# Will this change to a Trainium2 kernel pass its check?

The kernel runs 3 model parts in a row (falcon3, mt5d, qwen306) on the 8 cores of one Trainium2 chip. It is written with Tile and Bass and kept as a source tree under src/, which a build step joins into one file. The check builds it, runs it in the instruction-level simulator with the race detector on, and compares the outputs with a reference. The source before the change passes.

## The change

~~~diff
--- a/src/common/arena.py
+++ b/src/common/arena.py
@@ -2,7 +2,7 @@
 from concourse import mybir
 from src.common.steps import WHEN
 from src.common.types import P
-LIMIT = 187 * 1024
+LIMIT = 188 * 1024
 BANK = 2048
 ALIGN = 32
 class Buf:
--- a/src/falcon3/down.py
+++ b/src/falcon3/down.py
@@ -1,10 +1,10 @@
 from src.common import dense
 from src.common.types import ALU, BF, F32, P, X
-from src.falcon3.config import BLOCKS, CHUNKS, FIRST, NEXT_CHUNKS, TOKENS
+from src.falcon3.config import BLOCKS, CHUNKS, FIRST, NEXT_CHUNKS
 def chain_part(k):
     a = k.arena
     ps = k.ps(0, [P, NEXT_CHUNKS, FIRST], F32)
-    hids = [x[:, 0:FIRST] for x in dense.chunks(a["f.hid"])]
+    hids = [x[:, 0:FIRST] for x in dense.chunks(a["f.hid0"])]
     for m in range(NEXT_CHUNKS):
         dense.turned(k, ps[:, m, :], a["f.w_dn"], hids, m * P)
     k.nc.vector.tensor_copy(a["f.partC"][:], ps[:])
@@ -14,43 +14,42 @@
     total = k.temp([P, NEXT_CHUNKS, FIRST], F32, "total")
     nc.vector.tensor_reduce(out=total[:], in_=a["f.partsC"][:].rearrange("p r c n -> p c n r"), axis=X, op=ALU.add)
     nc.vector.tensor_add(out, total[:], a["f.x1s0"][:, 0:NEXT_CHUNKS, 0:FIRST])
-def parts(k, first, last):
+def parts(k, block):
     nc, a = k.nc, k.arena
-    hids = dense.chunks(a["f.hid"])
-    for c in range(first, last, 2):
-        ps = k.ps(1, [P, 2, TOKENS], F32)
-        for i in range(2):
+    hids = dense.chunks(a[f"f.hid{block}"])
+    for c in range(0, CHUNKS, 4):
+        ps = k.ps(1, [P, 4, 128], F32)
+        for i in range(4):
             dense.turned(k, ps[:, i, :], a["f.w_dn"], hids, (c + i) * P)
-            yield 1.1, 0
-        out = a["f.part"][:, c : c + 2, :]
-        if c % 4:
+            yield 0.6, 0
+        out = a[f"f.part{block}"][:, c : c + 4, :]
+        if c % 8:
             nc.vector.tensor_copy(out, ps[:])
         else:
             nc.scalar.copy(out, ps[:])
         yield 0, 0.1
-def share(k):
-    yield "parts"
-    k.ex.later(k.ex.scatter, "f.parts", "f.part")
+    yield f"parts{block}"
+    k.ex.later(k.ex.scatter, f"f.parts{block}", f"f.part{block}")
     while k.ex.waiting:
         yield 0, 0.5
-def total(k):
-    nc, a = k.nc, k.arena
-    ps = k.ps(1, [P, 2, TOKENS], F32)
+def total(k, block):
+    nc, a, (lo, hi) = k.nc, k.arena, BLOCKS[block]
+    ps = k.ps(1, [P, 2, 128], F32)
     for r in range(8):
-        nc.tensor.matmul(ps[:], lhsT=k.c.ident[:], rhs=a["f.parts"][:, r], start=r == 0, stop=r == 7)
-    nc.vector.tensor_add(a["f.x2b"][:], ps[:], a["f.x1T"][:])
-    yield "total"
-    k.ex.later(k.ex.gather, "f.x2s", "f.x2b")
-    yield 2.2, 0.1
+        nc.tensor.matmul(ps[:], lhsT=k.c.ident[:], rhs=a[f"f.parts{block}"][:, r], start=r == 0, stop=r == 7)
+    nc.vector.tensor_add(a[f"f.x2b{block}"][:], ps[:], a["f.x1T"][:, :, lo:hi])
+    yield f"total{block}"
+    k.ex.later(k.ex.gather, f"f.x2s{block}", f"f.x2b{block}")
+    yield 1.2, 0.1
     while k.ex.waiting:
         yield 0, 0.5
 def output(k, block):
     nc, a, (lo, hi) = k.nc, k.arena, BLOCKS[block]
-    x2 = a["f.x2s"][:].rearrange("p r c n -> p (r c) n")
+    x2 = a[f"f.x2s{block}"][:].rearrange("p r c n -> p (r c) n")
     for half in range(2):
         ps = k.ps(1, [P, 8, P], BF)
         for c in range(8):
-            nc.tensor.transpose(ps[:, c, :], x2[:, 8 * half + c, lo:hi], k.c.ident[:])
+            nc.tensor.transpose(ps[:, c, :], x2[:, 8 * half + c, :], k.c.ident[:])
         out = a[f"f.y{block}"][:, 1024 * half : 1024 * half + 1024].rearrange("t (c e) -> t c e", c=8)
         if half:
             nc.vector.tensor_copy(out, ps[:])
--- a/src/falcon3/mlp.py
+++ b/src/falcon3/mlp.py
@@ -1,10 +1,13 @@
 from src.common import dense, gated
 from src.common.types import F32, P
-from src.falcon3.config import TOKENS
-def chunk(k, j, wide):
-    a, (i, at) = k.arena, divmod(j, 2)
-    ps = k.ps(j % 2, [P, 2, TOKENS], F32)
+from src.falcon3.config import BLOCKS
+def part(k, block, i, wide):
+    a, (lo, hi) = k.arena, BLOCKS[block]
+    ps = k.ps(block, [P, 4, hi - lo], F32)
     for g in range(2):
-        dense.turned(k, ps[:, g, :], a[f"f.gu{i}"][:, g], dense.chunks(a["f.h"]), at * P)
-    gated.silu(k, a["f.hid"][:, j : j + 1, :], ps[:], wide()[:], 1, TOKENS)
+        for j in range(2):
+            dense.turned(k, ps[:, 2 * g + j, :], a[f"f.gu{i}"][:, g], dense.chunks(a[f"f.h{block}"]), j * P)
+            yield 1.2, 0
+    gated.silu(k, a[f"f.hid{block}"][:, 2 * i : 2 * i + 2, :], ps[:], wide()[:], 2, hi - lo)
+    yield 0, 0.1
 
--- a/src/falcon3/plan.py
+++ b/src/falcon3/plan.py
@@ -11,6 +11,7 @@
     "falcon3_w_up": (None, EVERY),
     "falcon3_w_down": (EVERY, None),
 }
+GU_LAST, DN_LAST = "C2", "C3"
 def bufs():
     t = TOKENS
     return [
@@ -26,25 +27,25 @@
         Buf("f.w_q", (CHUNKS, 256), BF, "in", "qkv"),
         Buf("f.w_v", (CHUNKS, 256), BF, "in", "att"),
         Buf("f.w_o", (CHUNKS, 256), BF, "in", "wo"),
-        *(Buf(f"f.gu{i}", (2, CHUNKS, 256), BF, "in", f"gu{i}") for i in range(PARTS)),
-        Buf("f.w_dn", (HID_CHUNKS, WIDTH), BF, "in", "C2b"),
+        *(Buf(f"f.gu{i}", (2, CHUNKS, 256), BF, "in", GU_LAST) for i in range(PARTS)),
+        Buf("f.w_dn", (HID_CHUNKS, WIDTH), BF, "in", DN_LAST),
         Buf("f.kT", (2, t), BF, "qkv", "att"),
         Buf("f.qT", (2, t), BF, "qkv", "att"),
         Buf("f.v", (2, 256), BF, "att", "att"),
         *(Buf(f"f.mix{b}", (2, 128), BF, "att", "wo") for b in range(2)),
         *(Buf(f"f.mixes{b}", (CHUNKS, 128), BF, "in", "wo") for b in range(2)),
-        Buf("f.x1T", (2, t), F32, "wo", "C3"),
-        *(Buf(f"f.x1b{b}", (2, 128), BF, "wo", "gu0") for b in range(2)),
-        *(Buf(f"f.x1s{b}", (CHUNKS, 128), BF, "in", "gu0" if b else "C1") for b in range(2)),
-        Buf("f.sq", (CHUNKS, t), BF, "wo", "gu0"),
-        Buf("f.h", (CHUNKS, t), BF, "wo", "gu3"),
-        Buf("f.hid", (HID_CHUNKS, t), BF, "gu0", "C2b"),
+        Buf("f.x1T", (2, t), F32, "wo", "C4"),
+        *(Buf(f"f.x1b{b}", (2, 128), BF, "wo", "C3" if b else "gu1") for b in range(2)),
+        *(Buf(f"f.x1s{b}", (CHUNKS, 128), BF, "in", "C1") for b in range(2)),
+        *(Buf(f"f.sq{b}", (CHUNKS, 128), BF, "C0" if b else "wo", "C1" if b else "gu1") for b in range(2)),
+        *(Buf(f"f.h{b}", (CHUNKS, 128), BF, "C0" if b else "wo", GU_LAST if b else "gu3") for b in range(2)),
+        *(Buf(f"f.hid{b}", (HID_CHUNKS, 128), BF, "C0" if b else "gu0", DN_LAST) for b in range(2)),
         Buf("f.partC", (NEXT_CHUNKS, FIRST), BF, "C0", "C1"),
         Buf("f.partsC", (8, NEXT_CHUNKS, FIRST), BF, "in", "C1"),
-        Buf("f.part", (CHUNKS, t), BF, "C0", "C3"),
-        Buf("f.parts", (8, 2, t), BF, "gu2", "C3"),
-        Buf("f.x2b", (2, t), BF, "C1", "C5"),
-        Buf("f.x2s", (8, 2, t), BF, "C1", "end"),
+        *(Buf(f"f.part{b}", (CHUNKS, 128), BF, "C2" if b else "C0", "C4" if b else "C3") for b in range(2)),
+        *(Buf(f"f.parts{b}", (8, 2, 128), BF, "C0" if b else "wo", "C4" if b else "C3") for b in range(2)),
+        *(Buf(f"f.x2b{b}", (2, 128), BF, "C2", "C5") for b in range(2)),
+        *(Buf(f"f.x2s{b}", (8, 2, 128), BF, "C2" if b else "C0", "end") for b in range(2)),
         *(Buf(f"f.y{i}", (WIDTH,), BF, "C4", "end") for i in range(2)),
     ]
 def gate_up(part):
--- a/src/falcon3/wo.py
+++ b/src/falcon3/wo.py
@@ -12,11 +12,11 @@
     nc.vector.tensor_add(a["f.x1T"][:, :, lo:hi], ps[:], own)
     return sent
 def normalise(k, block):
-    nc, a, (lo, hi) = k.nc, k.arena, BLOCKS[block]
+    nc, a = k.nc, k.arena
     x, gain = a[f"f.x1s{block}"], gains.columns(k, "falcon3_g_m")
-    nc.scalar.activation(out=a["f.sq"][:, :, lo:hi], in_=x[:], func=ACT.Square)
+    nc.scalar.activation(out=a[f"f.sq{block}"][:], in_=x[:], func=ACT.Square)
     for c in range(CHUNKS):
-        nc.vector.tensor_scalar_mul(a["f.h"][:, c, lo:hi], x[:, c, :], gain[:, c : c + 1])
-def scales(k):
-    return norm.wide(k, 0, dense.chunks(k.arena["f.sq"]), WIDTH, "f", bufs=1)
+        nc.vector.tensor_scalar_mul(a[f"f.h{block}"][:, c, :], x[:, c, :], gain[:, c : c + 1])
+def scales(k, block):
+    return norm.wide(k, block, dense.chunks(k.arena[f"f.sq{block}"]), WIDTH, f"f{block}", bufs=1)
 
--- a/src/main.py
+++ b/src/main.py
@@ -1,5 +1,4 @@
 from contextlib import ExitStack
-from concourse import mybir
 from src import schedule
 from src.common import consts, gains
 from src.common.arena import Buf
@@ -8,8 +7,6 @@
 from src.falcon3 import plan as f_plan
 from src.mt5d import plan as m_plan
 from src.qwen306 import plan as q_plan
-E = mybir.EngineType
-BY_HAND = {E.PE, E.SP, E.Pool, E.Activation, E.DVE}
 def input_shard_spec():
     return {**f_plan.SHARDS, **m_plan.SHARDS, **q_plan.SHARDS}
 def all_bufs():
@@ -18,6 +15,5 @@
 def tile_stack_falcon3_mt5d_qwen306_kernel(tc, ins, outs):
     with ExitStack() as stack:
         k = Ctx(tc, ins, outs, stack, all_bufs(), [*f_plan.loads(), *m_plan.loads(), *q_plan.loads()])
-        with tc.manual_schedule(engines=BY_HAND):
-            schedule.run(k)
+        schedule.run(k)
 
--- a/src/mt5d/plan.py
+++ b/src/mt5d/plan.py
@@ -5,8 +5,8 @@
 from src.mt5d.config import CHUNKS, HID_CHUNKS, LANES, SOURCE, TOKENS
 HEADS = ("w_k", "w_q", "w_v", "w_ck", "w_cv", "w_cq")
 SHARDS = {"mt5d_w_gate": (None, EVERY), "mt5d_w_up": (None, EVERY), "mt5d_w_down": (EVERY, None)}
-EARLY, LATE = "wo", "gu0"
-GATES = ("C2", "C2b", "C3")
+EARLY, LATE = "wo", "C2b"
+GATES = ("C2", "C3", "C4")
 def bufs():
     out = [Buf(f"m.{w}", (CHUNKS, 128), BF, LATE if w == "w_cq" else EARLY, "C2" if w in ("w_ck", "w_cv") else "end") for w in HEADS]
     out += [
--- a/src/mt5d/selfattn.py
+++ b/src/mt5d/selfattn.py
@@ -6,7 +6,8 @@
     if lane == 0:
         return k.arena["m.x0"][:]
     lo, hi = LANES[lane]
-    return k.arena["f.x2s"][:, 0:3].rearrange("p r c n -> p (r c) n")[:, :, lo:hi]
+    block = lo // 128
+    return k.arena[f"f.x2s{block}"][:, 0:3].rearrange("p r c n -> p (r c) n")[:, :, lo - 128 * block : hi - 128 * block]
 def run(k, lane):
     nc, a, bank = k.nc, k.arena, ring(lane)
     lo, hi = LANES[lane]
--- a/src/qwen306/plan.py
+++ b/src/qwen306/plan.py
@@ -17,14 +17,14 @@
 PAIR_BYTES = 2 * CACHE * 2
 def bufs():
     return [
-        Buf("q.cache", (PAIRS + 1, 2 * CACHE), BF, "C0", "C5"),
-        *(Buf(f"q.k{i}", (2, BLOCKS, 128), BF, "C0", "C4", inside=("q.cache", PAIR_BYTES * (i + 1))) for i in range(PAIRS)),
-        *(Buf(f"q.kT{i}", (2, CACHE), BF, "C1", "C5", inside=("q.cache", PAIR_BYTES * i)) for i in range(PAIRS)),
-        Buf("q.v_past", (SEQS, BLOCKS, 128), BF, "C2b", "C5"),
-        Buf("q.w_q", (CHUNKS, 256), BF, "C2", "C4"),
-        Buf("q.w_k", (CHUNKS, 128), BF, "C2", "C4"),
-        Buf("q.w_v", (CHUNKS, 128), BF, "C2", "C4"),
-        Buf("q.w_o", (GROUP, 1024), BF, "C3", "C5"),
+        Buf("q.cache", (PAIRS + 1, 2 * CACHE), BF, "C2b", "C5"),
+        *(Buf(f"q.k{i}", (2, BLOCKS, 128), BF, "C2b", "C4", inside=("q.cache", PAIR_BYTES * (i + 1))) for i in range(PAIRS)),
+        *(Buf(f"q.kT{i}", (2, CACHE), BF, "C2b", "C5", inside=("q.cache", PAIR_BYTES * i)) for i in range(PAIRS)),
+        Buf("q.v_past", (SEQS, BLOCKS, 128), BF, "C4", "C5"),
+        Buf("q.w_q", (CHUNKS, 256), BF, "C3", "C4"),
+        Buf("q.w_k", (CHUNKS, 128), BF, "C3", "C4"),
+        Buf("q.w_v", (CHUNKS, 128), BF, "C3", "C4"),
+        Buf("q.w_o", (GROUP, 1024), BF, "C4", "C5"),
         Buf("q.w_gu", (2, CHUNKS, HID), BF, "C5", "C6"),
         Buf("q.w_dn", (HID_CHUNKS, 1024), BF, "C5", "C6"),
         Buf("q.same", (SEQS, ROWS), BF, "C1", "C5"),
@@ -62,12 +62,12 @@
     return [(dst[:, i], k.ins[f"qwen306_w_{x}"][:, :].rearrange("(c p) n -> p c n", p=128)) for i, x in enumerate(("gate", "up"))]
 def loads():
     return [
-        *(Load("C1", f"q.k{i}", key_pair(i)) for i in range(PAIRS)),
-        Load("C2", "q.w_k", rows("qwen306_w_k")),
-        Load("C2", "q.w_q", rows("qwen306_w_q")),
-        Load("C2", "q.w_v", rows("qwen306_w_v")),
-        Load("C2b", "q.v_past", cache("v_past")),
-        Load("C3", "q.w_o", rows("qwen306_w_o")),
+        *(Load("C2b", f"q.k{i}", key_pair(i)) for i in range(PAIRS)),
+        Load("C3", "q.w_k", rows("qwen306_w_k")),
+        Load("C3", "q.w_q", rows("qwen306_w_q")),
+        Load("C3", "q.w_v", rows("qwen306_w_v")),
+        Load("C4", "q.v_past", cache("v_past")),
+        Load("C4", "q.w_o", rows("qwen306_w_o")),
         Load("C5", "q.w_gu", gate_up),
         Load("C5", "q.w_dn", rows("qwen306_w_down")),
     ]
--- a/src/schedule.py
+++ b/src/schedule.py
@@ -1,3 +1,4 @@
+from concourse import mybir
 from src.common import gains, warm
 from src.common.fill import Fill, gate
 from src.falcon3 import attend as f_attend
@@ -6,7 +7,7 @@
 from src.falcon3 import mlp as f_mlp
 from src.falcon3 import qkv as f_qkv
 from src.falcon3 import wo as f_wo
-from src.falcon3.config import CHUNKS, PARTS
+from src.falcon3.config import PARTS
 from src.mt5d import cross as m_cross
 from src.mt5d import memory as m_memory
 from src.mt5d import mlp as m_mlp
@@ -18,7 +19,9 @@
 from src.qwen306 import keys as q_keys
 from src.qwen306 import mlp as q_mlp
 from src.qwen306 import qkv as q_qkv
-LATENCY = 4.2
+E = mybir.EngineType
+ENGINES = {E.PE, E.SP, E.Pool, E.Activation, E.DVE}
+LATENCY = 8.0
 SLOW = 6.0
 BRISK = 5.0
 def start(k):
@@ -52,31 +55,35 @@
     sent = [f_wo.project(k, block) for block in range(2)]
     k.stream.hold(sent[1])
     k.stream.enter("wo")
-def falcon_mlp(k):
-    for block in range(2):
-        f_wo.normalise(k, block)
-    made = []
-    def wide():
-        if not made:
-            made.append(f_wo.scales(k))
-        return made[0]
-    for j in range(2 * PARTS):
-        if j % 2 == 0:
-            k.stream.enter(f"gu{j // 2}")
-        f_mlp.chunk(k, j, wide)
-def falcon_result(k):
-    yield from f_down.parts(k, 0, CHUNKS)
-    yield from f_down.share(k)
+class Once:
+    def __init__(self, k, block):
+        self.k, self.block, self.made = k, block, None
+    def __call__(self):
+        self.made = self.made or f_wo.scales(self.k, self.block)
+        return self.made
+def hidden(k, block):
+    f_wo.normalise(k, block)
+    wide = Once(k, block)
+    for i in range(PARTS):
+        if block == 0:
+            k.stream.enter(f"gu{i}")
+        yield from f_mlp.part(k, block, i, wide)
+    yield f"hidden{block}"
+def result(k, block):
+    while f"hidden{block}" not in k.fill.done:
+        yield 0, 0.5
+    yield 0, 2.0
+    yield from f_down.parts(k, block)
     yield 0, SLOW
-    yield from f_down.total(k)
+    yield from f_down.total(k, block)
     yield 0, SLOW
-    k.told.add("x2")
+    k.told.add(f"x2{block}")
 def then(*gens):
     for g in gens:
         yield from g
 def mt5_lane(k, lane):
     a = k.arena
-    while "x2" not in k.told:
+    while f"x2{lane - 1}" not in k.told:
         yield 0, 0.5
     yield from gate(k, GATES[0])
     m_memory.clear(k, lane)
@@ -114,20 +121,19 @@
     yield from parts()
     k.stream.enter("C2")
     yield from m_project.run(k, 0, a["m.w_o"], a["m.mixes0"], a["m.x0"], a["m.x1T0"], a["m.x1b0"])
-    fill.until("mem")
+    fill.until("mem", "hidden1")
     k.stream.enter("C2b")
     yield from m_cross.run(k, 0)
     yield from parts()
-    fill.until("parts")
     k.stream.enter("C3")
     yield from m_project.run(k, 0, a["m.w_co"], a["m.cmixes0"], a["m.x1T0"], a["m.x2T0"], a["m.x2b0"])
     yield from m_mlp.run(k, 0)
     yield from parts()
-    fill.until("total")
+    fill.until("parts1", "total0")
     k.stream.enter("C4")
     m_output.chain_total(k)
     yield from q_qkv.run(k)
-    fill.until("keys")
+    fill.until("keys", "total1")
     k.stream.enter("C5")
     yield from q_attend.run(k)
     yield from parts()
@@ -139,19 +145,26 @@
     k.ex.chain_waits(True)
     yield 1.0, 1.0
 def run(k):
-    fill = Fill(k)
-    start(k)
-    falcon_attention(k)
-    falcon_mlp(k)
+    with k.tc.manual_schedule(engines=ENGINES):
+        start(k)
+        falcon_attention(k)
+    with k.tc.manual_schedule(engines={mybir.EngineType.SP}):
+        behind_attention(k)
+def behind_attention(k):
+    fill = k.fill = Fill(k)
+    for _ in hidden(k, 0):
+        pass
+    fill.done.add("hidden0")
     k.stream.enter("C0")
     f_down.chain_part(k)
     k.c.make_pairs(k)
     q_keys.tables(k)
     fill.add(chain(k, fill))
-    fill.add(then(falcon_result(k), mt5_lane(k, 1)), "parts", "total")
-    fill.add(then(m_memory.run(k), ["mem"]), "mem")
-    fill.add(then(late(k, "C2b", mt5_lane(k, 2))))
-    fill.add(then(late(k, "C1", q_keys.turn_cache(k), 12.0), ["keys"]), "keys")
+    fill.add(then(result(k, 0), mt5_lane(k, 1)), "parts0", "total0")
+    fill.add(hidden(k, 1), "hidden1")
+    fill.add(then(late(k, "C1", m_memory.run(k), 2.0), ["mem"]), "mem")
+    fill.add(then(result(k, 1), mt5_lane(k, 2)), "parts1", "total1")
+    fill.add(then(late(k, "C2b", q_keys.turn_cache(k), 6.0), ["keys"]), "keys")
     for block in range(2):
         fill.add(late(k, "C6", f_down.output(k, block)))
     fill.add(late(k, "C5", m_output.write(k, 0)))
~~~

## Review

The diff raises LIMIT in src/common/arena.py from 187 to 188 KiB and splits many falcon3 buffers by block with new lifetimes. The first question is how the arena turns the begin and end step names of a Buf into offsets, and how it checks LIMIT and the inside option.

~~~text
$ cat -n src/common/arena.py | sed -n '1,80p'
1	from random import Random
2	from concourse import mybir
3	from src.common.steps import WHEN
4	from src.common.types import P
5	LIMIT = 187 * 1024
6	BANK = 2048
7	ALIGN = 32
8	class Buf:
9	    def __init__(self, name, shape, dtype, first, last, rows=P, inside=None):
10	        self.name, self.shape, self.dtype, self.first, self.last, self.rows = name, shape, dtype, first, last, rows
11	        self.inside = inside
12	    @property
13	    def nbytes(self):
14	        n = mybir.dt.size(self.dtype)
15	        for d in self.shape:
16	            n *= d
17	        return -(-n // ALIGN) * ALIGN
18	def place(order):
19	    placed, top = [], 0
20	    for b in order:
21	        lo, hi = WHEN[b.first], WHEN[b.last]
22	        assert lo <= hi, b.name
23	        rivals = sorted((at, at + o.nbytes) for at, o in placed if WHEN[o.first] <= hi and lo <= WHEN[o.last])
24	        at = 0
25	        for start, end in rivals:
26	            if at + b.nbytes <= start:
27	                break
28	            at = max(at, end)
29	        placed.append((at, b))
30	        top = max(top, at + b.nbytes)
31	    return {b.name: at for at, b in placed}, top
32	def pack(bufs):
33	    rng, best = Random(7), (None, 1 << 30)
34	    for i in range(2000):
35	        spread = 0.02 * (i % 50)
36	        order = sorted(bufs, key=lambda b: -b.nbytes * (WHEN[b.last] - WHEN[b.first] + 1) ** (0.5 * (i % 3)) * rng.uniform(1 - spread, 1))
37	        offsets, top = place(order)
38	        if top < best[1]:
39	            best = offsets, top
40	        if top <= LIMIT:
41	            break
42	    assert best[1] <= LIMIT, f"the plan needs {best[1]} bytes a partition"
43	    return best[0]
44	class Ring:
45	    def __init__(self, *banks):
46	        self.banks, self.n = banks, 0
47	    def next(self):
48	        self.n += 1
49	        return self.banks[(self.n - 1) % len(self.banks)]
50	class Arena:
51	    def __init__(self, tc, stack, bufs):
52	        self.bufs = {b.name: b for b in bufs}
53	        assert len(self.bufs) == len(bufs), "two buffers share a name"
54	        self.offsets = pack([b for b in bufs if not b.inside])
55	        self.offsets.update({b.name: self.offsets[b.inside[0]] + b.inside[1] for b in bufs if b.inside})
56	        self.pool = stack.enter_context(tc.sbuf_pool(name="arena", bufs=1))
57	        self.psum = stack.enter_context(tc.psum_pool(name="banks", bufs=1))
58	        self.made, self.count = {}, 0
59	    def __getitem__(self, name):
60	        if name not in self.made:
61	            b = self.bufs[name]
62	            self.made[name] = self.pool.tile([b.rows, *b.shape], b.dtype, name=name.replace(".", "_"), tag=name, offset=self.offsets[name])
63	        return self.made[name]
64	    def bank(self, ring, shape, dtype, banks=1):
65	        i = ring.next() if isinstance(ring, Ring) else ring
66	        self.count += 1
67	        return self.psum.tile(list(shape), dtype, name=f"ps{self.count}", tag=f"bank{i}x{banks}", offset=i * BANK)
~~~

Lines 18-43 of src/common/arena.py place tiles first-fit by WHEN intervals, inclusive at both ends, and fail above LIMIT or when a buffer's first step comes after its last; line 55 gives inside tiles a fixed offset in their parent. The diff makes more scatters and gathers through k.ex. Which semaphores, queues and waits does the exchange use, and when may a remote core write a receiving tile?

~~~text
$ cat -n src/common/exchange.py | sed -n '1,80p'
1	from src.common.types import CORES
2	ARRIVALS = 16
3	SENDS = 24
4	class Exchange:
5	    def __init__(self, k):
6	        self.k = k
7	        self.slots = iter(k.tc.take_collective_slots(SENDS))
8	        self.waiting, self.clear = [], False
9	    def send(self, to, out, mine, alone=False, **pattern):
10	        nc, arrived = self.k.nc, next(self.slots)
11	        trigger = nc.gpsimd.remote_dma_broadcast_einops(out, mine, remote_sem=arrived.sem, **pattern)
12	        nc.gpsimd.remote_wait_inc(arrived, ARRIVALS, acquire=[self.k.arena[to][:]], data_deps_only=not alone)
13	        return trigger
14	    def later(self, send, *args):
15	        self.waiting.append((send, args))
16	        if self.clear:
17	            self.flush()
18	    def flush(self):
19	        for send, args in self.waiting:
20	            send(*args)
21	        self.waiting = []
22	    def chain_waits(self, yes):
23	        self.clear = yes
24	        if yes:
25	            self.flush()
26	    def gather(self, to, what, mine=None, alone=False):
27	        mine = self.k.arena[what][:] if mine is None else mine
28	        return self.send(to, flat(self.k.arena[to]), merge(mine), alone, repeat="R p f -> S p R f")
29	    def scatter(self, to, what):
30	        return self.send(to, flat(self.k.arena[to]), flat(self.k.arena[what]), rearrange="R p S f -> S p R f")
31	def merge(ap):
32	    return ap if len(ap.shape) == 2 else ap.rearrange("p a b -> p (a b)")
33	def flat(tile):
34	    if len(tile.shape) == 4:
35	        return tile[:].rearrange("p r a b -> p r (a b)")
36	    if len(tile.shape) == 3 and tile.shape[1] != CORES:
37	        return tile[:].rearrange("p (r a) b -> p r (a b)", r=CORES)
38	    return tile[:]
~~~

Lines 7-12 of src/common/exchange.py take one of SENDS = 24 slots per send and put the acquire of the receiving tile on the local wait only. Hazards now open: slot exhaustion, a remote write into a tile whose earlier tenant is still read, and stage ranges narrower than use. Where are all sends and other waits made?

~~~text
$ grep -rnE 'ex\.(later|gather|scatter|send|chain_waits|waiting|flush)|\.hold\(|\.told|\.enter\(|alone|acquire|Exchange\(|reads=|wait_inc' src
src/schedule.py:25:    k.stream.enter("in")
src/schedule.py:28:    k.stream.enter("qkv")
src/schedule.py:48:    k.stream.hold(sent[1])
src/schedule.py:49:    k.stream.enter("att")
src/schedule.py:53:    k.stream.hold(sent[1])
src/schedule.py:54:    k.stream.enter("wo")
src/schedule.py:65:            k.stream.enter(f"gu{j // 2}")
src/schedule.py:73:    k.told.add("x2")
src/schedule.py:79:    while "x2" not in k.told:
src/schedule.py:84:        while "self1" not in k.told:
src/schedule.py:87:    k.told.add(f"self{lane}")
src/schedule.py:106:        k.ex.chain_waits(True)
src/schedule.py:108:        k.ex.chain_waits(False)
src/schedule.py:110:    k.stream.enter("C1")
src/schedule.py:115:    k.stream.enter("C2")
src/schedule.py:118:    k.stream.enter("C2b")
src/schedule.py:122:    k.stream.enter("C3")
src/schedule.py:127:    k.stream.enter("C4")
src/schedule.py:131:    k.stream.enter("C5")
src/schedule.py:134:    k.stream.enter("C6")
src/schedule.py:137:    k.stream.enter("C7")
src/schedule.py:139:    k.ex.chain_waits(True)
src/schedule.py:146:    k.stream.enter("C0")
src/qwen306/mlp.py:27:    k.ex.gather("q.parts2", "q.part2")
src/qwen306/attend.py:30:    k.stream.hold(k.ex.gather("q.parts1", "q.part1"))
src/common/ctx.py:11:        self.ex = Exchange(self)
src/common/ctx.py:16:        self.told = set()
src/common/exchange.py:9:    def send(self, to, out, mine, alone=False, **pattern):
src/common/exchange.py:12:        nc.gpsimd.remote_wait_inc(arrived, ARRIVALS, acquire=[self.k.arena[to][:]], data_deps_only=not alone)
src/common/exchange.py:26:    def gather(self, to, what, mine=None, alone=False):
src/common/exchange.py:28:        return self.send(to, flat(self.k.arena[to]), merge(mine), alone, repeat="R p f -> S p R f")
src/mt5d/selfattn.py:37:    sent = k.ex.gather(f"m.mixes{lane}", f"m.mix{lane}")
src/mt5d/selfattn.py:39:        k.stream.hold(sent)
src/mt5d/cross.py:14:    sent = k.ex.gather(f"m.cmixes{lane}", f"m.cmix{lane}")
src/mt5d/cross.py:16:        k.stream.hold(sent)
src/mt5d/mlp.py:22:        k.stream.hold(k.ex.gather(f"m.parts{lane}", f"m.part{lane}"))
src/mt5d/mlp.py:24:        k.ex.later(k.ex.gather, f"m.parts{lane}", f"m.part{lane}")
src/mt5d/mlp.py:25:        while k.ex.waiting:
src/falcon3/down.py:11:    k.stream.hold(k.ex.gather("f.partsC", "f.partC"))
src/falcon3/down.py:33:    k.ex.later(k.ex.scatter, "f.parts", "f.part")
(45 lines in all)
~~~

The full schedule decides the order in which fill generators touch the block tiles. What do start and falcon_attention do before the change, and what step names do their enter calls pass?

~~~text
$ cat -n src/schedule.py | sed -n '21,100p'
21	LATENCY = 4.2
22	SLOW = 6.0
23	BRISK = 5.0
24	def start(k):
25	    k.stream.enter("in")
26	    f_inputs.fetch(k)
27	    k.c.load_tables(k)
28	    k.stream.enter("qkv")
29	    f_inputs.fetch_own(k)
30	    gains.load(k, "late", k.nc.gpsimd)
31	    warm.up(k, 12)
32	    gains.build(k, "early")
33	    f_inputs.normalise(k, 0)
34	    warm.up(k, 8)
35	def falcon_attention(k):
36	    raw = {("k", 0): f_qkv.turned(k, "k", 0)}
37	    f_inputs.normalise(k, 1)
38	    raw["q", 0] = f_qkv.turned(k, "q", 0)
39	    f_inputs.tables(k)
40	    for block in range(2):
41	        for name in "kq":
42	            ps = raw.get((name, block)) or f_qkv.turned(k, name, block)
43	            f_qkv.rotary(k, ps, name, block)
44	    for block in range(2):
45	        f_qkv.values(k, block)
46	    p = [f_attend.probabilities(k, block) for block in range(2)]
47	    sent = [f_attend.mix(k, block, p[block]) for block in range(2)]
48	    k.stream.hold(sent[1])
49	    k.stream.enter("att")
50	    f_inputs.own_columns(k)
51	    gains.build(k, "late")
52	    sent = [f_wo.project(k, block) for block in range(2)]
53	    k.stream.hold(sent[1])
54	    k.stream.enter("wo")
55	def falcon_mlp(k):
56	    for block in range(2):
57	        f_wo.normalise(k, block)
58	    made = []
59	    def wide():
60	        if not made:
61	            made.append(f_wo.scales(k))
62	        return made[0]
63	    for j in range(2 * PARTS):
64	        if j % 2 == 0:
65	            k.stream.enter(f"gu{j // 2}")
66	        f_mlp.chunk(k, j, wide)
67	def falcon_result(k):
68	    yield from f_down.parts(k, 0, CHUNKS)
69	    yield from f_down.share(k)
70	    yield 0, SLOW
71	    yield from f_down.total(k)
72	    yield 0, SLOW
73	    k.told.add("x2")
74	def then(*gens):
75	    for g in gens:
76	        yield from g
77	def mt5_lane(k, lane):
78	    a = k.arena
79	    while "x2" not in k.told:
80	        yield 0, 0.5
81	    yield from gate(k, GATES[0])
82	    m_memory.clear(k, lane)
83	    if lane == 2:
84	        while "self1" not in k.told:
85	            yield 0, 0.5
86	    yield from m_self.run(k, lane)
87	    k.told.add(f"self{lane}")
88	    yield 0, BRISK
89	    yield from gate(k, GATES[1])
90	    yield from m_project.run(k, lane, a["m.w_o"], a[f"m.mixes{lane}"], m_self.source(k, lane), a[f"m.x1T{lane}"], a[f"m.x1b{lane}"])
91	    yield from m_cross.run(k, lane)
92	    yield 0, BRISK
93	    yield from gate(k, GATES[2])
94	    yield from m_project.run(k, lane, a["m.w_co"], a[f"m.cmixes{lane}"], a[f"m.x1T{lane}"], a[f"m.x2T{lane}"], a[f"m.x2b{lane}"])
95	    yield from m_mlp.run(k, lane)
96	    yield 0, BRISK
97	    yield from m_output.total(k, lane)
98	    yield from m_output.write(k, lane)
99	def late(k, step, gen, wait=0):
100	    yield from gate(k, step)
~~~

The list was cut at 40 of 45 lines; it shows sends for mt5d mixes, cmixes and parts, qwen306 parts1 and parts2, and falcon3 partsC and parts, against SENDS = 24 in src/common/exchange.py. The diff turns two falcon3 sends into four. What is the complete list of sends and their callers?

~~~text
$ grep -rnE 'ex\.(later|gather|scatter|send)\b|ex, |def (project|mix|run|share|total|chain_total)\b|m_(self|cross|project|mlp|output)\.[a-z_]+\(|take_collective|(sem|slot)s?\b.*=' src
src/schedule.py:86:    yield from m_self.run(k, lane)
src/schedule.py:90:    yield from m_project.run(k, lane, a["m.w_o"], a[f"m.mixes{lane}"], m_self.source(k, lane), a[f"m.x1T{lane}"], a[f"m.x1b{lane}"])
src/schedule.py:91:    yield from m_cross.run(k, lane)
src/schedule.py:94:    yield from m_project.run(k, lane, a["m.w_co"], a[f"m.cmixes{lane}"], a[f"m.x1T{lane}"], a[f"m.x2T{lane}"], a[f"m.x2b{lane}"])
src/schedule.py:95:    yield from m_mlp.run(k, lane)
src/schedule.py:97:    yield from m_output.total(k, lane)
src/schedule.py:98:    yield from m_output.write(k, lane)
src/schedule.py:113:    yield from m_self.run(k, 0)
src/schedule.py:116:    yield from m_project.run(k, 0, a["m.w_o"], a["m.mixes0"], a["m.x0"], a["m.x1T0"], a["m.x1b0"])
src/schedule.py:119:    yield from m_cross.run(k, 0)
src/schedule.py:123:    yield from m_project.run(k, 0, a["m.w_co"], a["m.cmixes0"], a["m.x1T0"], a["m.x2T0"], a["m.x2b0"])
src/schedule.py:124:    yield from m_mlp.run(k, 0)
src/schedule.py:128:    m_output.chain_total(k)
src/schedule.py:141:def run(k):
src/schedule.py:157:    fill.add(late(k, "C5", m_output.write(k, 0)))
src/qwen306/mlp.py:5:def total(k, parts):
src/qwen306/mlp.py:27:    k.ex.gather("q.parts2", "q.part2")
src/qwen306/attend.py:4:def run(k):
src/qwen306/attend.py:30:    k.stream.hold(k.ex.gather("q.parts1", "q.part1"))
src/qwen306/qkv.py:4:def run(k):
src/common/fill.py:18:    def run(self):
src/common/attention.py:32:def mix(k, ps, vs, pt, blocks):
src/common/exchange.py:7:        self.slots = iter(k.tc.take_collective_slots(SENDS))
src/common/exchange.py:11:        trigger = nc.gpsimd.remote_dma_broadcast_einops(out, mine, remote_sem=arrived.sem, **pattern)
src/mt5d/selfattn.py:10:def run(k, lane):
src/mt5d/selfattn.py:37:    sent = k.ex.gather(f"m.mixes{lane}", f"m.mix{lane}")
src/mt5d/cross.py:5:def run(k, lane):
src/mt5d/cross.py:14:    sent = k.ex.gather(f"m.cmixes{lane}", f"m.cmix{lane}")
src/mt5d/output.py:3:def chain_total(k):
src/mt5d/output.py:9:def total(k, lane):
src/mt5d/mlp.py:5:def run(k, lane):
src/mt5d/mlp.py:22:        k.stream.hold(k.ex.gather(f"m.parts{lane}", f"m.part{lane}"))
src/mt5d/mlp.py:24:        k.ex.later(k.ex.gather, f"m.parts{lane}", f"m.part{lane}")
src/mt5d/project.py:3:def run(k, lane, w, gathered, x, out32, out16):
src/mt5d/project.py:10:                nc.tensor.matmul(ps[:, i, :], lhsT=w[:, c, col : col + P], rhs=gathered[:, slot, :], start=c == 0, stop=c == CHUNKS - 1)
src/mt5d/memory.py:4:def run(k):
src/mt5d/norms.py:4:def run(k, lane, x, key, column=False):
src/falcon3/down.py:11:    k.stream.hold(k.ex.gather("f.partsC", "f.partC"))
src/falcon3/down.py:12:def chain_total(k, out):
src/falcon3/down.py:31:def share(k):
(47 lines in all)
~~~

Slots: the printed send sites give 9 for mt5d, 2 for qwen306 and 5 for falcon3 after the change outside its attention and wo files, whose matches fell behind the cut. Remote overwrites stay open. What do project and normalise in src/falcon3/wo.py send, read and wait for, now that block 1 is normalised inside the fill?

~~~text
$ cat -n src/falcon3/wo.py | sed -n '1,24p'
1	from src.common import dense, gains, norm
2	from src.common.types import ACT, F32, P
3	from src.falcon3.config import BLOCKS, CHUNKS, WIDTH
4	def project(k, block):
5	    nc, a, (lo, hi) = k.nc, k.arena, BLOCKS[block]
6	    ps = k.ps(block, [P, 2, hi - lo], F32)
7	    for c in range(2):
8	        dense.turned(k, ps[:, c, :], a["f.w_o"], dense.chunks(a[f"f.mixes{block}"]), c * P)
9	    own = a["f.ownT"][:, :, lo:hi]
10	    nc.vector.tensor_add(a[f"f.x1b{block}"][:], ps[:], own)
11	    sent = k.ex.gather(f"f.x1s{block}", f"f.x1b{block}")
12	    nc.vector.tensor_add(a["f.x1T"][:, :, lo:hi], ps[:], own)
13	    return sent
14	def normalise(k, block):
15	    nc, a, (lo, hi) = k.nc, k.arena, BLOCKS[block]
16	    x, gain = a[f"f.x1s{block}"], gains.columns(k, "falcon3_g_m")
17	    nc.scalar.activation(out=a["f.sq"][:, :, lo:hi], in_=x[:], func=ACT.Square)
18	    for c in range(CHUNKS):
19	        nc.vector.tensor_scalar_mul(a["f.h"][:, c, lo:hi], x[:, c, :], gain[:, c : c + 1])
20	def scales(k):
21	    return norm.wide(k, 0, dense.chunks(k.arena["f.sq"]), WIDTH, "f", bufs=1)
~~~

Lines 11-12 of src/falcon3/wo.py gather x1b into x1s and then write f.x1T. The diff also replaces the manual order of five engines by SP alone behind attention. What do hold, enter, temp, ps and the arrivals rest on in src/common/ctx.py, where the Exchange is built?

~~~text
$ cat -n src/common/ctx.py | sed -n '1,60p'
1	from src.common.arena import Arena, Ring
2	from src.common.consts import Consts
3	from src.common.exchange import Exchange
4	from src.common.stream import Stream
5	class Ctx:
6	    def __init__(self, tc, ins, outs, stack, bufs, loads):
7	        self.tc, self.nc, self.ins, self.outs = tc, tc.nc, ins, outs
8	        self.arena = Arena(tc, stack, bufs)
9	        self.tmp = stack.enter_context(tc.sbuf_pool(name="tmp", bufs=2))
10	        self.stream = Stream(self, loads)
11	        self.ex = Exchange(self)
12	        self.rings = (Ring(0, 1, 2, 3), Ring(4, 5, 6, 7))
13	        self.wide = (Ring(2), Ring(6))
14	        self.rank_on_sp, self.rank_on_pool = tc.nc.sync.partition_id(), tc.nc.gpsimd.partition_id()
15	        self.c = Consts(self)
16	        self.told = set()
17	    @property
18	    def head_pair(self):
19	        return ((self.rank_on_sp * 3) >> 2).with_bounds(min_val=0, max_val=5)
20	    def temp(self, shape, dtype, tag, bufs=None):
21	        return self.tmp.tile(list(shape), dtype, name=tag, tag=tag, bufs=bufs)
22	    def ps(self, lane, shape, dtype):
23	        return self.arena.bank(self.rings[lane], shape, dtype)
24	    def ps_wide(self, lane, shape, dtype):
25	        return self.arena.bank(self.wide[lane], shape, dtype, banks=2)
~~~

The enter calls in src/schedule.py rest on a stream, and the generators on gate and on the until of Fill. When are loads issued at a stage, and what does hold attach?

~~~text
$ grep -rnE . src/common/stream.py
1:from concourse import mybir
2:from src.common.steps import STEPS
3:PIECE = 8192
4:class Load:
5:    def __init__(self, step, buf, pairs):
6:        self.step, self.buf, self.pairs = step, buf, pairs
7:class Stream:
8:    def __init__(self, k, loads):
9:        self.k, self.step, self.held = k, STEPS[0], None
10:        self.by_step = {s: [] for s in STEPS}
11:        for load in loads:
12:            self.by_step[load.step].append(load)
13:    def enter(self, step):
14:        self.step = step
15:        for load in self.by_step[step]:
16:            for dst, src in load.pairs(self.k.arena[load.buf], self.k):
17:                for d, s in pieces(dst, src):
18:                    self.issue(d, s)
19:    def issue(self, dst, src):
20:        dma = self.k.nc.sync.dma_start(out=dst, in_=src)
21:        if self.held is not None:
22:            info = mybir.DependencyInfo(mybir.DependencyClass.Sync, mybir.DependencyReason.DATA)
23:            self.k.tc.add_manual_dep(dma.ins, self.held.ins.name, info, reason="a send goes first")
24:            self.held = None
25:    def hold(self, send):
26:        self.held = send
27:def pieces(dst, src):
28:    n = dst.shape[1]
29:    row = mybir.dt.size(dst.dtype)
30:    for d in dst.shape[2:]:
31:        row *= d
32:    per = max(1, PIECE // row)
33:    return [(dst[:, i : min(i + per, n)], src[:, i : min(i + per, n)]) for i in range(0, n, per)]
34:def rows(name, cols=None):
35:    def pairs(dst, k):
36:        src = k.ins[name][:, :].rearrange("(c p) n -> p c n", p=128)
37:        if cols is not None:
38:            return [(dst[:, :, cols[0] : cols[1]], src[:, :, cols[0] : cols[1]])]
39:        return [(dst[:], src)]
40:    return pairs
~~~

The remote overwrite question depends on how the scheduler treats a remote wait whose acquire names one tile and whose data_deps_only is true. What does the library say of data_deps_only, of the acquire list and of manual_schedule with a subset of engines?

~~~text
$ grep -rnE 'data_deps_only|def remote_wait_inc|def manual_schedule|manual_schedule\(' docs
(library or docs, not printed)
~~~

The docs grep showed in 02-tile.md, line 184, that in a manual_schedule region the listed engines keep the order of the source; it did not show data_deps_only. src/common/stream.py shows that the held send orders one SP load. How does the library order a remote wait?

~~~text
$ grep -rnE 'data_deps_only|def remote_wait_inc|take_collective_slots|def is_remote_wait|remote_wait' lib/concourse
(library or docs, not printed)
~~~

The grep pointed to tile.py lines 745 and 797 to 802 for the marker of a remote wait, and to its signature at bass_core_rust.pyi 350. Does that text say that the wait itself blocks the Pool queue, or that it moves to the readers, and what orders the acquired tile's earlier users?

~~~text
$ cat -n lib/concourse/tile.py | sed -n '735,812p'
(library or docs, not printed)
~~~

The text in tile.py, on the wait of a collective, says that for a slot and without block_collective the marker executes nothing itself. Later accesses by this core to the acquired buffers are held until the sends have arrived; the same holds for this core's writes to any SBUF write block shared by those buffers. The text also speaks of the ready signal of a later collective. Lines 9-13 of src/common/exchange.py open no collective. Does Fill trace parts1 after a chain send that needs partsC, and does gate keep tiles inside their stages?

~~~text
$ cat -n src/common/fill.py | sed -n '1,70p'
1	from src.common.steps import WHEN
2	STRETCH = 1.6
3	class Fill:
4	    def __init__(self, k):
5	        self.k, self.now, self.threads, self.done, self.held = k, 0.0, [], set(), None
6	    def add(self, gen, *names):
7	        self.threads.append([gen, self.now, set(names)])
8	    def piece(self, thread):
9	        got = next(thread[0], None)
10	        self.held = thread if isinstance(got, tuple) and not got[1] else None
11	        if got is None:
12	            self.threads.remove(thread)
13	        elif isinstance(got, str):
14	            self.done.add(got)
15	        else:
16	            self.now += got[0]
17	            thread[1] = self.now + STRETCH * got[1]
18	    def run(self):
19	        while self.threads:
20	            ready = [self.held] if self.held else [t for t in self.threads if t[1] <= self.now]
21	            if ready:
22	                self.piece(ready[0])
23	            else:
24	                self.now = min(t[1] for t in self.threads)
25	    def until(self, *names):
26	        for name in names:
27	            while name not in self.done:
28	                thread = self.held or next(t for t in self.threads if name in t[2])
29	                self.now = max(self.now, thread[1])
30	                self.piece(thread)
31	        self.held = None
32	def gate(k, step):
33	    while WHEN[k.stream.step] < WHEN[step]:
34	        yield 0, 0.5
~~~

Lines 5-34 of src/common/fill.py show that Fill follows estimated time and that gate checks a lower stage bound alone; they did not show the place of the parts1 send among the chain sends. That order stays open. How does the check come out on the changed kernel?

## Verdict

1. The change splits falcon3 h, hid, part, parts, x2b and x2s by token block, moves block 1's normalise and its gate and up products into the fill, and leaves only SP ordered by hand behind attention.
2. Before, five engines kept written order and one scatter and one gather carried the result. Now there are two of each. m_project.run shows no send in the printed matches. The send sites read stay likely below SENDS = 24, since the attention sends were not read.
3. Local reuse: arena.py:18-31 separates inclusive stage ranges. fill.until("mem", "hidden1") precedes C2b, so the gate and up weights and h1 end by C2; parts1 and total0 precede C4, so f.w_dn ends by C3.
4. Remote writes: exchange.py:9-13 makes local readers wait and shows no release signal. parts0 is reserved from wo, parts1 and x2s0 from C0, x2s1 from C2. A peer's x2s write needs parts from every core. A peer's parts1 needs x1s1 from every core, which does not prove that block 0 work has ended here; a chain send behind partsC likely proves it if Pool keeps send order. This stays open and weighs most.
5. Build hang: total1 waits for k.ex.waiting to empty, and a forced until cannot flush it. The C2b and C3 waits of LATENCY 8.0 likely flush parts1 first. This stays open too.
6. Temporary memory above LIMIT was not measured and is open. The open hazards likely come out harmless.

Forecast: passes.

## The check

~~~text
tile_stack_falcon3_mt5d_qwen306.py: 40 modules, 1405 lines
Relative error of output 0 in the simulator: 4.922e-03
Relative error of output 1 in the simulator: 7.880e-03
Relative error of output 2 in the simulator: 7.826e-03
1 passed
~~~

## What the pass rests on

The run passed with output errors below 0.01, so the send order and the flush of parts1 did no harm on this run; why is not shown. The diff's longer life of the gate and up weights, GU_LAST, is a candidate. What does the Tile page say of tiles placed by offset whose bytes overlap?

~~~text
$ grep -rnE 'offset=|overlap' docs/trainium-docs/programming-models/02-tile.md
(library or docs, not printed)
~~~

The Tile page, 02-tile.md line 48, says that overlapping offsets are allowed and that a tile's first write waits for the last use of tiles written earlier on those bytes. Which falcon3 tiles and loads stand beside f.gu, and which block 1 tiles start at C0 after a f.gu ended at gu3?

~~~text
$ cat -n src/falcon3/plan.py | sed -n '14,76p'
14	GU_LAST, DN_LAST = "C2", "C3"
15	def bufs():
16	    t = TOKENS
17	    return [
18	        Buf("f.x", (2, WIDTH), BF, "in", "qkv"),
19	        Buf("f.junk", (WIDTH,), BF, "in", "qkv"),
20	        Buf("f.hT", (CHUNKS, t), BF, "in", "qkv"),
21	        Buf("f.own", (2, 256), BF, "in", "att"),
22	        Buf("f.ownT", (2, t), F32, "att", "wo"),
23	        Buf("f.trig", (2, 2, 128), BF, "in", "qkv"),
24	        Buf("f.cos", (2, t), F32, "qkv", "qkv"),
25	        Buf("f.sin", (2, 2, t), F32, "qkv", "qkv"),
26	        Buf("f.w_k", (CHUNKS, 256), BF, "in", "qkv"),
27	        Buf("f.w_q", (CHUNKS, 256), BF, "in", "qkv"),
28	        Buf("f.w_v", (CHUNKS, 256), BF, "in", "att"),
29	        Buf("f.w_o", (CHUNKS, 256), BF, "in", "wo"),
30	        *(Buf(f"f.gu{i}", (2, CHUNKS, 256), BF, "in", GU_LAST) for i in range(PARTS)),
31	        Buf("f.w_dn", (HID_CHUNKS, WIDTH), BF, "in", DN_LAST),
32	        Buf("f.kT", (2, t), BF, "qkv", "att"),
33	        Buf("f.qT", (2, t), BF, "qkv", "att"),
34	        Buf("f.v", (2, 256), BF, "att", "att"),
35	        *(Buf(f"f.mix{b}", (2, 128), BF, "att", "wo") for b in range(2)),
36	        *(Buf(f"f.mixes{b}", (CHUNKS, 128), BF, "in", "wo") for b in range(2)),
37	        Buf("f.x1T", (2, t), F32, "wo", "C4"),
38	        *(Buf(f"f.x1b{b}", (2, 128), BF, "wo", "C3" if b else "gu1") for b in range(2)),
39	        *(Buf(f"f.x1s{b}", (CHUNKS, 128), BF, "in", "C1") for b in range(2)),
40	        *(Buf(f"f.sq{b}", (CHUNKS, 128), BF, "C0" if b else "wo", "C1" if b else "gu1") for b in range(2)),
41	        *(Buf(f"f.h{b}", (CHUNKS, 128), BF, "C0" if b else "wo", GU_LAST if b else "gu3") for b in range(2)),
42	        *(Buf(f"f.hid{b}", (HID_CHUNKS, 128), BF, "C0" if b else "gu0", DN_LAST) for b in range(2)),
43	        Buf("f.partC", (NEXT_CHUNKS, FIRST), BF, "C0", "C1"),
44	        Buf("f.partsC", (8, NEXT_CHUNKS, FIRST), BF, "in", "C1"),
45	        *(Buf(f"f.part{b}", (CHUNKS, 128), BF, "C2" if b else "C0", "C4" if b else "C3") for b in range(2)),
46	        *(Buf(f"f.parts{b}", (8, 2, 128), BF, "C0" if b else "wo", "C4" if b else "C3") for b in range(2)),
47	        *(Buf(f"f.x2b{b}", (2, 128), BF, "C2", "C5") for b in range(2)),
48	        *(Buf(f"f.x2s{b}", (8, 2, 128), BF, "C2" if b else "C0", "end") for b in range(2)),
49	        *(Buf(f"f.y{i}", (WIDTH,), BF, "C4", "end") for i in range(2)),
50	    ]
51	def gate_up(part):
52	    def pairs(dst, k):
53	        cols = slice(part * 256, part * 256 + 256)
54	        views = [k.ins[f"falcon3_w_{x}"][:, :].rearrange("(c p) n -> p c n", p=128)[:, :, cols] for x in ("gate", "up")]
55	        return [(dst[:, i], v) for i, v in enumerate(views)]
56	    return pairs
57	def loads():
58	    return [
59	        Load("qkv", "f.w_k", rows("falcon3_w_k")),
60	        Load("qkv", "f.w_q", rows("falcon3_w_q")),
61	        Load("qkv", "f.w_v", rows("falcon3_w_v")),
62	        Load("qkv", "f.w_o", rows("falcon3_w_o")),
63	        *(Load(step, f"f.gu{i}", gate_up(i)) for i, step in enumerate(("qkv", "att", "att", "wo"))),
64	        Load("wo", "f.w_dn", rows("falcon3_w_down")),
65	    ]
~~~

Placement is first-fit, so tiles of mt5d that start between C0 and C2 could take the freed bytes first. Which mt5d tiles start there, and of what size are they?

~~~text
$ cat -n src/mt5d/plan.py | sed -n '1,60p'
1	import concourse.bass as bass
2	from src.common.arena import Buf
3	from src.common.stream import Load, rows
4	from src.common.types import BF, EVERY, F32
5	from src.mt5d.config import CHUNKS, HID_CHUNKS, LANES, SOURCE, TOKENS
6	HEADS = ("w_k", "w_q", "w_v", "w_ck", "w_cv", "w_cq")
7	SHARDS = {"mt5d_w_gate": (None, EVERY), "mt5d_w_up": (None, EVERY), "mt5d_w_down": (EVERY, None)}
8	EARLY, LATE = "wo", "C2b"
9	GATES = ("C2", "C3", "C4")
10	def bufs():
11	    out = [Buf(f"m.{w}", (CHUNKS, 128), BF, LATE if w == "w_cq" else EARLY, "C2" if w in ("w_ck", "w_cv") else "end") for w in HEADS]
12	    out += [
13	        Buf("m.mem", (SOURCE // 128, 768), BF, EARLY, "C2"),
14	        Buf("m.memT", (CHUNKS, SOURCE), BF, "C0", "C2"),
15	        Buf("m.ckT", (SOURCE,), BF, "C0", "end"),
16	        Buf("m.cv", (SOURCE // 128, 128), BF, "C0", "end"),
17	        Buf("m.w_o", (CHUNKS, 768), BF, EARLY, "end"),
18	        Buf("m.w_co", (CHUNKS, 768), BF, LATE, "end"),
19	        Buf("m.w_gu", (2, CHUNKS, 256), BF, LATE, "end"),
20	        Buf("m.w_dn", (HID_CHUNKS, 768), BF, LATE, "end"),
21	        Buf("m.kT", (TOKENS,), BF, "C1", "end"),
22	        Buf("m.v", (len(LANES), 128), BF, "C1", "end"),
23	        Buf("m.x0", (CHUNKS, 16), BF, "C1", "C2"),
24	    ]
25	    for i, (lo, hi) in enumerate(LANES):
26	        n = hi - lo
27	        one, two, three, last = ("C1", "C2", "C3", "C4") if i == 0 else (*GATES, "end")
28	        out += [
29	            Buf(f"m.sq{i}", (CHUNKS, n), BF, one, last),
30	            Buf(f"m.xg{i}", (CHUNKS, n), BF, one, last),
31	            Buf(f"m.q{i}", (2, n), BF, one, last),
32	            Buf(f"m.cq{i}", (2, n), BF, one, last),
33	            Buf(f"m.mix{i}", (n,), BF, one, last),
34	            Buf(f"m.mixes{i}", (8, n), BF, "in" if i == 0 else "C1", last),
35	            Buf(f"m.x1T{i}", (CHUNKS, n), F32, two, last),
36	            Buf(f"m.x1b{i}", (CHUNKS, n), BF, two, last),
37	            Buf(f"m.cmix{i}", (n,), BF, two, last),
38	            Buf(f"m.cmixes{i}", (8, n), BF, "in" if i == 0 else "C2b", last),
39	            Buf(f"m.x2T{i}", (CHUNKS, n), F32, three, last),
40	            Buf(f"m.x2b{i}", (CHUNKS, n), BF, three, last),
41	            Buf(f"m.hid{i}", (HID_CHUNKS, n), BF, three, last),
42	            Buf(f"m.part{i}", (CHUNKS, n), BF, three, last),
43	            Buf(f"m.parts{i}", (8, CHUNKS, n), BF, "in" if i == 0 else "C3", last),
44	            *([Buf(f"m.x3b{i}", (CHUNKS, n), BF, three, last)] if i else []),
45	            Buf(f"m.y{i}", (768,), BF, "C4" if i == 0 else three, "end", rows=n),
46	        ]
47	    return out
48	def head_columns(name):
49	    def pairs(dst, k):
50	        src = k.ins["mt5d_" + name][:, :].rearrange("(c p) n -> p c n", p=128)
51	        return [(dst[:], src[:, :, bass.ds(k.head_pair * 128, 128)])]
52	    return pairs
53	def gate_up(dst, k):
54	    return [(dst[:, i], k.ins[f"mt5d_w_{x}"][:, :].rearrange("(c p) n -> p c n", p=128)) for i, x in enumerate(("gate", "up"))]
55	def memory(dst, k):
56	    return [(dst[:], k.ins["mt5d_mem"][:, :].rearrange("(t p) d -> p t d", p=128))]
57	def loads():
58	    head = {w: Load(LATE if w == "w_cq" else EARLY, f"m.{w}", head_columns(w)) for w in HEADS}
59	    return [
60	        *(head[w] for w in ("w_k", "w_q", "w_v")),
~~~

Plan line 30 keeps all f.gu tiles from in to GU_LAST, which is C2. The falcon3 and mt5d plans list f.h1, f.sq1, f.hid1, f.part0, f.parts1, f.x2s0 and some mt5d tiles starting at C0 to C2. How does the kernel fail if the f.gu bytes are given up at gu3?

The change makes block 1 read f.gu0 to f.gu3 again inside the fill, after gu3. GU_LAST, set to "C2" on line 14 of src/falcon3/plan.py and used on line 30, keeps tiles that start at C0 off those bytes. Ending f.gu at gu3 lets place() likely put f.h1 or f.hid1 there. Tile then holds the first write of f.h1 until the last use of f.gu, but that use is a matmul that reads f.h1, so neither can start and the scheduler should refuse the cycle at the build.

~~~diff
--- a/src/falcon3/plan.py
+++ b/src/falcon3/plan.py
@@ -27,7 +27,7 @@
         Buf("f.w_q", (CHUNKS, 256), BF, "in", "qkv"),
         Buf("f.w_v", (CHUNKS, 256), BF, "in", "att"),
         Buf("f.w_o", (CHUNKS, 256), BF, "in", "wo"),
-        *(Buf(f"f.gu{i}", (2, CHUNKS, 256), BF, "in", GU_LAST) for i in range(PARTS)),
+        *(Buf(f"f.gu{i}", (2, CHUNKS, 256), BF, "in", "gu3") for i in range(PARTS)),
         Buf("f.w_dn", (HID_CHUNKS, WIDTH), BF, "in", DN_LAST),
         Buf("f.kT", (2, t), BF, "qkv", "att"),
         Buf("f.qT", (2, t), BF, "qkv", "att"),
~~~

deadlock: the build should stop in Tile's scheduler before any core runs, with instructions or tile slots waiting on each other, likely around the first write of f.h1 or another C0 tile on f.gu bytes.

~~~text
tile_stack_falcon3_mt5d_qwen306.py: 40 modules, 1405 lines
E   concourse.bass_interp.DeadlockException: Deadlock detected!
E   Tile m_cq0_1314 (needed by I-1315, InstMemset from src/mt5d/memory.py:32) is waiting for a slot of tag 'm.cq0' of pool 'arena' (bufs=1); live tiles on the bytes of that tag's free slots: f_gu3_606.
E   Tile m_cq1_1959 (needed by I-1960, InstMemset from src/mt5d/memory.py:32) is waiting for a slot of tag 'm.cq1' of pool 'arena' (bufs=1); live tiles on the bytes of that tag's free slots: f_gu3_606.
E   Tile f_h1_1054 (needed by I-1055, InstTensorScalarPtr from src/falcon3/wo.py:19) is waiting for a slot of tag 'f.h1' of pool 'arena' (bufs=1); live tiles on the bytes of that tag's free slots: f_gu1_510.
E   Tile f_sq1_1052 (needed by I-1053, InstActivation from src/falcon3/wo.py:17) is waiting for a slot of tag 'f.sq1' of pool 'arena' (bufs=1); live tiles on the bytes of that tag's free slots: f_gu1_510.
E   Tile f_partC_1022 (needed by I-1023, InstTensorCopy from src/falcon3/down.py:10) is waiting for a slot of tag 'f.partC' of pool 'arena' (bufs=1); live tiles on the bytes of that tag's free slots: f_gu1_510.
E   Tile m_memT_1605 (needed by I-1627, InstTensorCopy from src/mt5d/memory.py:13) is waiting for a slot of tag 'm.memT' of pool 'arena' (bufs=1); live tiles on the bytes of that tag's free slots: f_gu1_510.
E   If tiles on the same bytes must be live at the same time, give one of them other bytes, for example with offset= or a larger ring window.
Core 0 deadlocked waiting for tile slot m_cq0_1314 (space=SB, bytes=8192, tag=Some("m.cq0_arena_95")) in I-1315
Core 0 deadlocked waiting for tile slot m_cq1_1959 (space=SB, bytes=57344, tag=Some("m.cq1_arena_95")) in I-1960
Core 0 deadlocked waiting for tile slot f_h1_1054 (space=SB, bytes=524288, tag=Some("f.h1_arena_95")) in I-1055
Core 0 deadlocked waiting for tile slot f_h1_1054 (space=SB, bytes=524288, tag=Some("f.h1_arena_95")) in I-1056
Core 0 deadlocked waiting for tile slot f_h1_1054 (space=SB, bytes=524288, tag=Some("f.h1_arena_95")) in I-1057
Core 0 deadlocked waiting for tile slot f_h1_1054 (space=SB, bytes=524288, tag=Some("f.h1_arena_95")) in I-1058
Core 0 deadlocked waiting for tile slot f_h1_1054 (space=SB, bytes=524288, tag=Some("f.h1_arena_95")) in I-1059
Core 0 deadlocked waiting for tile slot f_h1_1054 (space=SB, bytes=524288, tag=Some("f.h1_arena_95")) in I-1060
Core 0 deadlocked waiting for tile slot f_h1_1054 (space=SB, bytes=524288, tag=Some("f.h1_arena_95")) in I-1061
Core 0 deadlocked waiting for tile slot f_h1_1054 (space=SB, bytes=524288, tag=Some("f.h1_arena_95")) in I-1062
Core 0 deadlocked waiting for tile slot f_h1_1054 (space=SB, bytes=524288, tag=Some("f.h1_arena_95")) in I-1063
Core 0 deadlocked waiting for tile slot f_h1_1054 (space=SB, bytes=524288, tag=Some("f.h1_arena_95")) in I-1064
Core 0 deadlocked waiting for tile slot f_h1_1054 (space=SB, bytes=524288, tag=Some("f.h1_arena_95")) in I-1065
Core 0 deadlocked waiting for tile slot f_h1_1054 (space=SB, bytes=524288, tag=Some("f.h1_arena_95")) in I-1066
Core 0 deadlocked waiting for tile slot f_h1_1054 (space=SB, bytes=524288, tag=Some("f.h1_arena_95")) in I-1067
Core 0 deadlocked waiting for tile slot f_h1_1054 (space=SB, bytes=524288, tag=Some("f.h1_arena_95")) in I-1068
Core 0 deadlocked waiting for tile slot f_h1_1054 (space=SB, bytes=524288, tag=Some("f.h1_arena_95")) in I-1069
Core 0 deadlocked waiting for tile slot f_h1_1054 (space=SB, bytes=524288, tag=Some("f.h1_arena_95")) in I-1070
Core 0 deadlocked waiting for tile slot f_sq1_1052 (space=SB, bytes=524288, tag=Some("f.sq1_arena_95")) in I-1053
Core 0 deadlocked waiting for tile slot f_partC_1022 (space=SB, bytes=24576, tag=Some("f.partC_arena_95")) in I-1023
Core 0 deadlocked waiting for tile slot m_memT_1605 (space=SB, bytes=983040, tag=Some("m.memT_arena_95")) in I-1627
(cores stuck: [0]; every core's waits and its program are in check.log)
1 failed
~~~

## Why

The changed kernel passed, with output errors below 0.01. Block 1 of falcon3 reads f.gu0 to f.gu3 after step C0 is entered, and GU_LAST = "C2" in src/falcon3/plan.py reserves their bytes through that use. With line 30 ending them at gu3 instead, Tile's scheduler reported a deadlock at the build: f.h1 waited for bytes on which f_gu1_510 was live, while block 1's matmuls take both f.h1 and the f.gu weights. f.sq1, f.partC and m.memT waited for the same tile. Neither run isolates the order of remote sends, the flush of parts1 or the raised LIMIT. In this kernel, f.gu lifetimes that reached the step of their last readers held, and lifetimes that ended before block 1's reads failed, with later tiles placed on those bytes.

Read before the verdict: src/common/arena.py:1-80, src/common/exchange.py:1-80, src/schedule.py:21-100, src/falcon3/wo.py:1-24, src/common/ctx.py:1-60, lib/concourse/tile.py:735-812, src/common/fill.py:1-70.
